# Will this change to a Trainium2 kernel pass its check?

The kernel runs 3 model parts in a row (electra, cnx2, lstm) on the 8 cores of one Trainium2 chip. It is written with Tile and Bass and kept as a source tree under src/, which a build step joins into one file. The check builds it, runs it in the instruction-level simulator with the race detector on, and compares the outputs with a reference. The source before the change passes.

## The change

~~~diff
--- a/src/common/stream.py
+++ b/src/common/stream.py
@@ -7,8 +7,8 @@
     def __init__(self, env):
         self.env, self.at, self.own, self.here = env, 0, 0, {}
         self.ring = [env.tc.alloc_semaphore(f"load{i}") for i in range(RING)]
-    def issue(self, s, loads, queue=None, gate=None):
-        eng = queue or self.env.nc.sync
+    def issue(self, s, loads, gate=None):
+        eng = self.env.nc.sync
         if gate and loads:
             gate[0].hold(eng, gate[1])
         for load in loads:
@@ -17,12 +17,12 @@
             if turn:
                 eng.wait_ge(self.ring[slot], LOADED * turn)
             self.start(s, eng, load, self.ring[slot], LOADED * (turn + 1))
-    def issue_pool(self, s, *groups):
+    def issue_groups(self, s, eng, *groups):
         for group in groups:
             self.own += 1
-            sem = self.env.tc.alloc_semaphore(f"pload{self.own}")
+            sem = self.env.tc.alloc_semaphore(f"own{self.own}")
             for load in group:
-                self.start(s, self.env.nc.gpsimd, load, sem, LOADED * len(group))
+                self.start(s, eng, load, sem, LOADED * len(group))
     def start(self, s, eng, load, sem, count):
         eng.dma_start(out=load.dst, in_=load.src).then_inc(sem, LOADED)
         self.here.setdefault(load.name, []).append((sem, count))
--- a/src/schedule.py
+++ b/src/schedule.py
@@ -11,14 +11,14 @@
 from src.lstm import prepare
 from src.lstm import rows as lrows
 def electra(env, s):
-    issue = env.stream.issue
+    issue, groups = env.stream.issue, env.stream.issue_groups
     x, small = eloads.first(env)
     issue(s, x)
-    issue(s, small, queue=env.nc.scalar)
+    groups(s, env.nc.scalar, small[0:2], small[2:3], small[3:])
     constants.build(env, s, 3072)
     exchange.hello(env, s)
     env.read_core_index("pool")
-    env.stream.issue_pool(s, eloads.residual(env), eloads.rows(env), columns.loads(env, "e_stage", eloads.vectors(env)), cloads.small(env, 0), cloads.small(env, 1), lloads.state(env))
+    groups(s, env.nc.gpsimd, eloads.residual(env), eloads.rows(env), columns.loads(env, "e_stage", eloads.vectors(env)), cloads.small(env, 0), cloads.small(env, 1), lloads.state(env))
     env.stream.hold(env.nc.sync, "e_wv")
     issue(s, eloads.second(env))
     env.read_core_index("sp")
@@ -29,10 +29,10 @@
     rows.between(env, s)
     marks = rows.mix_out(env, s)
     hid = ffn.up(env, s, marks)
-    issue(s, lloads.w_back(env, "act")[30:36], queue=env.nc.scalar)
+    groups(s, env.nc.scalar, lloads.w_back(env, "act")[30:36])
     cprep.cols(env, s, 1, (2, 0))
     prepare.initial(env, s, (2, 1))
-    env.stream.issue_pool(s, lloads.w_back(env, "pool")[36:])
+    groups(s, env.nc.gpsimd, lloads.w_back(env, "pool")[36:])
     cprep.diagonals(env, s, 0, 3, 7)
     leave.turn(env, s, ffn.down(env, s, hid))
     return lloads.w_in(env) + lloads.mlp_small(env) + lloads.mlp(env)
~~~

## Review

The change moves the scalar-queue loads in src/schedule.py from the shared semaphore ring to own semaphores per group. This look asks how src/common/stream.py sets up the ring, counts turns and records what a hold waits on.

~~~text
$ cat -n src/common/stream.py | sed -n '1,60p'
1	RING = 16
2	LOADED = 16
3	class Load:
4	    def __init__(self, name, dst, src):
5	        self.name, self.dst, self.src = name, dst, src
6	class Stream:
7	    def __init__(self, env):
8	        self.env, self.at, self.own, self.here = env, 0, 0, {}
9	        self.ring = [env.tc.alloc_semaphore(f"load{i}") for i in range(RING)]
10	    def issue(self, s, loads, queue=None, gate=None):
11	        eng = queue or self.env.nc.sync
12	        if gate and loads:
13	            gate[0].hold(eng, gate[1])
14	        for load in loads:
15	            slot, turn = self.at % RING, self.at // RING
16	            self.at += 1
17	            if turn:
18	                eng.wait_ge(self.ring[slot], LOADED * turn)
19	            self.start(s, eng, load, self.ring[slot], LOADED * (turn + 1))
20	    def issue_pool(self, s, *groups):
21	        for group in groups:
22	            self.own += 1
23	            sem = self.env.tc.alloc_semaphore(f"pload{self.own}")
24	            for load in group:
25	                self.start(s, self.env.nc.gpsimd, load, sem, LOADED * len(group))
26	    def start(self, s, eng, load, sem, count):
27	        eng.dma_start(out=load.dst, in_=load.src).then_inc(sem, LOADED)
28	        self.here.setdefault(load.name, []).append((sem, count))
29	        s.done_at.setdefault((sem, count), []).append(self.env.arena[load.name][:])
30	    def hold(self, engine, *names, first=None):
31	        for name in names:
32	            last = {sem.num: (sem, count) for sem, count in self.here[name][:first]}
33	            for sem, count in last.values():
34	                engine.wait_ge(sem, count)
~~~

The ring has 16 slots, and each reuse waits for the previous load of that slot, while own groups have no wait. This look asks in which order src/schedule.py issues loads and places the waits between them.

~~~text
$ cat -n src/schedule.py | sed -n '1,75p'
1	from src.cnx2 import layer as cnx2
2	from src.cnx2 import loads as cloads
3	from src.cnx2 import prepare as cprep
4	from src.common import columns, constants, exchange
5	from src.common.lines import section
6	from src.common.map import place
7	from src.electra import attend, ffn, leave, qkv, rows
8	from src.electra import loads as eloads
9	from src.lstm import layer as lstm
10	from src.lstm import loads as lloads
11	from src.lstm import prepare
12	from src.lstm import rows as lrows
13	def electra(env, s):
14	    issue = env.stream.issue
15	    x, small = eloads.first(env)
16	    issue(s, x)
17	    issue(s, small, queue=env.nc.scalar)
18	    constants.build(env, s, 3072)
19	    exchange.hello(env, s)
20	    env.read_core_index("pool")
21	    env.stream.issue_pool(s, eloads.residual(env), eloads.rows(env), columns.loads(env, "e_stage", eloads.vectors(env)), cloads.small(env, 0), cloads.small(env, 1), lloads.state(env))
22	    env.stream.hold(env.nc.sync, "e_wv")
23	    issue(s, eloads.second(env))
24	    env.read_core_index("sp")
25	    qkv.run(env, s)
26	    attend.run(env, s)
27	    issue(s, eloads.third(env) + cloads.weights(env, 0) + cloads.weights(env, 1) + lloads.w_back(env)[0:30] + lloads.initial(env), gate=s.board["e_mixR"][0])
28	    env.read_core_index("act")
29	    rows.between(env, s)
30	    marks = rows.mix_out(env, s)
31	    hid = ffn.up(env, s, marks)
32	    issue(s, lloads.w_back(env, "act")[30:36], queue=env.nc.scalar)
33	    cprep.cols(env, s, 1, (2, 0))
34	    prepare.initial(env, s, (2, 1))
35	    env.stream.issue_pool(s, lloads.w_back(env, "pool")[36:])
36	    cprep.diagonals(env, s, 0, 3, 7)
37	    leave.turn(env, s, ffn.down(env, s, hid))
38	    return lloads.w_in(env) + lloads.mlp_small(env) + lloads.mlp(env)
39	def run(env):
40	    place(env.arena)
41	    constants.identity(env)
42	    with section(env, "main") as s:
43	        left = electra(env, s)
44	        cnx2.run(env, s, left)
45	        posts = lstm.run(env, s, left)
46	        banks = [b[:] for b in env.arena.banks]
47	        for line in (s.pe, s.act, s.dve):
48	            s.done(line, line.n, *banks)
49	    leave.store(env)
50	    lrows.store(env)
51	    for p in posts:
52	        p.store()
~~~

src/schedule.py uses the ring on the scalar queue at lines 17 and 32, and own groups at lines 21 and 35. This look asks how many loads the function first returns in src/electra/loads.py and how they share names.

~~~text
$ cat -n src/electra/loads.py | sed -n '1,80p'
1	from concourse import bass
2	from src.common.stream import Load
3	from src.electra.config import A_ROWS, B_ROWS, HALO, KEEP, WIN
4	def first(env):
5	    a, ins = env.arena, env.ins
6	    x = ins["electra_x"].rearrange("(t p) d -> p t d", p=128)
7	    kp = lambda n: ins[f"electra_w_{n}"].rearrange("(k p) c -> p k c", p=128)
8	    return [Load("e_x", a["e_x"][:, 0:2, :], x[:, 0:2, :]), Load("e_x", a["e_x"][:, 2:5, :], x[:, 2:5, :])], [
9	        Load("e_wqk", a["e_wqk"][:, :, 0:64], kp("q")), Load("e_wqk", a["e_wqk"][:, :, 64:128], kp("k")), Load("e_wv", a["e_wv"][:], kp("v")),
10	        *[Load("e_bqk", a["e_bqk"][64 * i:64 * i + 64, :], ins[f"electra_b_{n}"].unsqueeze(1)) for i, n in enumerate("qk")],
11	        Load("e_bv", a["e_bv"][:], ins["electra_b_v"].unsqueeze(1))]
12	def vectors(env):
13	    return [env.ins[f"electra_{n}"] for n in ("g_a", "b_a", "g_m", "b_m")]
14	def rows(env):
15	    a, ins = env.arena, env.ins
16	    out = [Load("e_vec", a["e_vec"][:, i, :], ins[f"electra_{n}"].partition_broadcast(KEEP)) for i, n in enumerate(("b_o", "g_a", "b_a", "b_down", "g_m", "b_m"))]
17	    return out + [Load("e_brow", a["e_brow"][0:1, :], ins["electra_b_up"].unsqueeze(0))]
18	def second(env):
19	    a, ins = env.arena, env.ins
20	    up = ins["electra_w_up"].rearrange("(k p) c -> p k c", p=128)
21	    return [Load("e_wo", a["e_wo"][:], ins["electra_w_o"].rearrange("(h e) d -> e h d", e=64)),
22	            *[Load("e_wup", a["e_wup"][:, :, 512 * g:512 * g + 512], up[:, :, 512 * g:512 * g + 512]) for g in range(4)]]
23	def residual(env):
24	    x, res, pid = env.ins["electra_x"], env.arena["e_res"], env.pid["pool"]
25	    return [Load("e_res", res[0:WIN - HALO, :], x[bass.ds(pid * B_ROWS + 253, WIN - HALO), :]),
26	            Load("e_res", res[WIN - HALO:WIN, :], x[bass.ds((pid * B_ROWS + 304) % 640, HALO), :]),
27	            Load("e_res", res[WIN:KEEP, :], x[bass.ds(pid * A_ROWS, A_ROWS), :])]
28	def third(env):
29	    a, down = env.arena, env.ins["electra_w_down"].rearrange("(k p) c -> p k c", p=128)
30	    return [Load("e_wdown", a["e_wdown"][:, :, 256 * h:256 * h + 256], down[:, :, 256 * h:256 * h + 256]) for h in range(2)]
~~~

The lines show six small loads, so the group sizes are 2, 1 and 3. Lines 32 and 35 of src/schedule.py take slices of w_back for the scalar and pool queues. This look asks what w_back returns in src/lstm/loads.py, what its second argument changes, and where its destination lies.

~~~text
$ cat -n src/lstm/loads.py | sed -n '1,80p'
1	from concourse import bass
2	from src.common import columns
3	from src.common.stream import Load
4	from src.lstm.config import BATCH, CT, SLOTS, UNITS, V
5	def state(env):
6	    a, ins, u0 = env.arena, env.ins, env.pid["pool"] * UNITS
7	    return [Load("l_h0", a["l_h0"][:], ins["lstm_h0"]),
8	            *[Load("l_c0", a["l_c0"][BATCH * j:BATCH * j + BATCH, :], ins["lstm_c0"][:, bass.ds(u0 + V * j, V)]) for j in range(CT)]]
9	def initial(env):
10	    a, b_in = env.arena, env.ins["lstm_b_in"].rearrange("(g u) -> g u", g=4)[:, bass.ds(env.pid["sp"] * UNITS, UNITS)]
11	    return [Load("l_bin", a["l_bin"][:], b_in.partition_broadcast(128))]
12	def w_in(env):
13	    src = env.ins["lstm_w_in"].rearrange("(k p) (g u) -> p k g u", p=128, g=4)[:, :, :, bass.ds(env.pid["sp"] * UNITS, UNITS)]
14	    return [Load("l_win", env.arena["l_win"][:, 6 * h:6 * h + 6, g, :], src[:, 6 * h:6 * h + 6, g, :]) for g in range(4) for h in range(2)]
15	def w_back(env, queue="sp"):
16	    src = env.ins["lstm_w_back"].rearrange("(r s q) (g u) -> s g r q u", r=8, s=SLOTS, q=16, g=4)[:, :, :, :, bass.ds(env.pid[queue] * UNITS, UNITS)]
17	    return [Load("l_wback", env.arena["l_wback"][:, s, g, :], src[s, g]) for s in range(SLOTS) for g in range(4)]
18	def mlp_small(env):
19	    a, ins = env.arena, env.ins
20	    out = columns.loads(env, "l_stage", [ins[f"lstm_{n}"] for n in ("g_m", "b_m", "b_mup")])
21	    out += [Load("l_bo", a["l_bo"][:], ins["lstm_b_o"].partition_broadcast(128)), Load("l_bmd", a["l_bmd"][:], ins["lstm_b_mdown"].partition_broadcast(128))]
22	    return out
23	def mlp(env):
24	    a, ins = env.arena, env.ins
25	    wo = ins["lstm_w_o"].rearrange("(r s q) c -> s r q c", r=8, s=SLOTS, q=16)
26	    out = [Load("l_wo", a["l_wo"][:, s, :], wo[s]) for s in range(SLOTS)]
27	    up = ins["lstm_w_mup"].rearrange("(k p) c -> p k c", p=128)
28	    out += [Load("l_wmup", a["l_wmup"][:, 3 * h:3 * h + 3, :], up[:, 3 * h:3 * h + 3, :]) for h in range(4)]
29	    down = ins["lstm_w_mdown"].rearrange("(m p) c -> p m c", p=128)
30	    return out + [Load("l_wmdown", a["l_wmdown"][:, m, :], down[:, m, :]) for m in range(3)]
~~~

The destinations of the moved loads come from the arena. src/schedule.py imports place from src/common/map.py. This look asks in which order that file stacks the regions, and which earlier ones lie under the loads that the change moves.

~~~text
$ cat -n src/common/map.py | sed -n '1,70p'
1	from src.cnx2 import plan as cnx2
2	from src.common import constants
3	from src.common.arena import TOTAL
4	from src.electra import plan as electra
5	from src.lstm import plan as lstm
6	def place(a):
7	    small = a.stack(0, constants.PLAN + cnx2.CONSTS + cnx2.SHARED + lstm.CONSTS)
8	    weights = a.stack(small, electra.WEIGHTS)
9	    assert a.stack(small, lstm.MLP + lstm.POST_ROWS) <= weights
10	    kept = a.stack(weights, electra.KEPT + cnx2.MAIL + cnx2.KEPT)
11	    state = a.stack(kept, lstm.STATE)
12	    bridge = a.stack(state, electra.CONSTS + electra.BRIDGE)
13	    work = max(a.stack(bridge, electra.FRONT), a.stack(bridge, electra.BACK), a.stack(state, cnx2.WORK))
14	    cweights = a.stack(work, cnx2.WEIGHTS)
15	    assert a.stack(work, lstm.POST) <= cweights
16	    end = a.stack(cweights, lstm.RECUR + lstm.STORED)
17	    assert end <= TOTAL
~~~

src/common/map.py stacks the recurrent weights after cnx2.WEIGHTS, above the work region, while the electra weights lie low. This look asks what src/electra/plan.py puts into WEIGHTS, KEPT, BRIDGE, FRONT and BACK, so which tiles the moved loads fill.

~~~text
$ cat -n src/electra/plan.py | sed -n '1,24p'
1	from src.common.arena import BF16, F32
2	from src.electra.config import D, E, HEADS, KEEP
3	WEIGHTS = [
4	    ("e_wqk", (128, 4, 128), BF16), ("e_wv", (128, 4, 64), BF16), ("e_wo", (64, HEADS, D), BF16),
5	    ("e_wup", (128, 4, 2048), BF16), ("e_wdown", (128, 16, D), BF16),
6	    ("e_brow", (128, 2048), BF16),
7	]
8	CONSTS = [
9	    ("e_bqk", (128, 1), BF16), ("e_bqk32", (128, 1), F32), ("e_bv", (64, 1), BF16), ("e_bv32", (64, 1), F32),
10	    ("e_vec", (KEEP, 6, D), BF16),
11	    ("e_res", (KEEP, D), BF16), ("e_stage", (16, 128), BF16), ("col_a", (128, 16), F32),
12	]
13	BRIDGE = [
14	    ("e_mixT", (64, 648), BF16), ("e_mixR", (64, HEADS, KEEP), BF16), ("e_x1", (KEEP, D), F32), ("e_bias", (KEEP, D), F32), ("e_mv", (KEEP, 8), F32),
15	]
16	FRONT = [
17	    ("e_x", (128, 5, D), BF16), ("e_xT", (128, 4, 640), BF16), ("e_qT", (64, 640), BF16), ("e_kT", (64, 640), BF16),
18	    ("e_v", (128, 5, E), BF16), ("e_p", (128, 2, 640), BF16), ("e_pT", (128, 2, 5, 128), BF16), ("e_max", (128, 8), F32), ("e_sum", (128, 8), F32),
19	]
20	BACK = [
21	    ("e_t", (KEEP, D), F32), ("e_stats", (KEEP, 24), F32), ("e_nx", (KEEP, D), BF16),
22	    ("e_nT", (128, 4, KEEP), BF16), ("e_hid", (128, 16, KEEP), BF16),
23	]
24	KEPT = [("e_y0", (KEEP, D), BF16), ("e_y0all", (KEEP, HEADS, D), BF16)]
~~~

The work region of src/common/map.py is reused between stages, and src/schedule.py hands the left loads to src/cnx2/layer.py. This look asks what orders those loads there, and what stands ahead of them on the sync queue.

~~~text
$ cat -n src/cnx2/layer.py | sed -n '1,45p'
1	from src.cnx2 import conv, ffn, finish, prepare, response
2	from src.common.exchange import Mail
3	from src.electra import leave
4	from src.lstm import prepare as lstm
5	def run(env, s, loads):
6	    h_mail, y_mail = ([Mail(env, f"c_{n}{h}") for h in range(2)] for n in "hy")
7	    z_mail = Mail(env, "c_z")
8	    def load(n, mail):
9	        env.stream.issue(s, [loads.pop(0) for _ in range(min(n, len(loads)))], gate=(mail.arrived, mail.arrived.n))
10	    s.meet(env.nc.scalar, env.nc.vector)
11	    for b in range(2):
12	        conv.norm(env, s, conv.conv(env, s, b, lambda k: k % 4 if b == 0 else k))
13	        conv.share(env, s, h_mail)
14	        if b == 0:
15	            finish.enter(env, s)
16	        finish.residual(env, s, b)
17	        prepare.fold_up(env, s, b)
18	        if b == 0:
19	            prepare.diagonals(env, s, 1, 0, 2)
20	        load(2 if b == 0 else 5, h_mail[1])
21	        if b == 1:
22	            s.need(env.nc.gpsimd, "c_hall1")
23	            leave.share(env, s)
24	        ffn.up(env, s, b)
25	        response.share(env, s, b, z_mail)
26	        load(2 if b == 0 else 4, z_mail)
27	        if b == 0:
28	            prepare.diagonals(env, s, 1, 2, 4)
29	        else:
30	            lstm.halve(env, s, range(0, 3))
31	        response.scale(env, s)
32	        ffn.down(env, s, b, y_mail)
33	        if b == 0:
34	            prepare.diagonals(env, s, 1, 4, 7)
35	        else:
36	            lstm.halve(env, s, range(3, 6))
37	        finish.add(env, s, b == 1)
38	        load(4 if b == 0 else 0, y_mail[1])
39	    for h in range(2):
40	        s.need(env.nc.gpsimd, f"c_y1{h}")
41	        m = h_mail[h].send(env, env.arena["y1all"][:, h, :, :], env.arena["c_y1"][:, h, :], "repeat", "R p f -> S p R f")
42	        s.note(f"y1all{h}", (h_mail[h].arrived, m))
43	        h_mail[h].close(s, [f"c_hall{h}", "y1all"], [f"c_h{h}", "c_y1"])
44	        y_mail[h].close(s, ["c_recv"], ["c_send"])
45	    z_mail.close(s, ["c_sizes"], ["c_ssq"])
~~~

src/lstm/layer.py issues the rest of the loads. This look asks which gates stand before each of these issues, since the ring positions there move back by twelve after the change.

~~~text
$ cat -n src/lstm/layer.py | sed -n '1,77p'
1	from concourse import mybir
2	from src.common import tables
3	from src.common.exchange import Mail
4	from src.lstm import prepare, rows
5	from src.lstm.config import GROUP, STEPS, XK
6	from src.lstm.post import Post
7	from src.lstm.recur import Recurrence
8	Act = mybir.ActivationFunctionType
9	PLAN = {
10	    4: ["0.project"], 5: ["0.share_x", "0.stats"], 6: ["0.turn"], 7: ["0.up01"], 8: ["0.up2", "1.project"], 9: ["1.share_x", "0.down", "1.stats"],
11	    10: ["0.share_parts", "1.turn", "0.total"], 11: ["0.share_out", "1.up01"],
12	}
13	TAIL = ["2.project", "2.share_x", "1.up2", "1.down", "2.stats", "x 1.share_parts", "2.turn", "2.up", "2.down",
14	        "2.share_parts", "1.total", "1.share_out", "2.total", "2.share_out"]
15	SENDS = ("share_x", "share_parts", "share_out")
16	LOADS = (3, 2, 2, 1, 1)
17	def run(env, s, loads):
18	    mails = {n: Mail(env, f"l_{n}") for n in ("x", "p0", "p1", "o0", "o1", "o2")}
19	    posts, rec = [Post(env, s, g, mails["x"], mails[f"p{g % 2}"], mails[f"o{g}"]) for g in range(3)], Recurrence(env, s)
20	    env.stream.issue(s, [loads.pop(0) for _ in range(6)], gate=s.board["y1all1"][0])
21	    tables.warm(env, s, Act.Sigmoid)
22	    rows.gather(env, s)
23	    for i in range(STEPS):
24	        step(env, s, rec, posts, i)
25	        if i < len(LOADS):
26	            env.stream.issue(s, [loads.pop(0) for _ in range(min(LOADS[i], len(loads)))], gate=(rec.mails[i % 2].arrived, rec.arrived[i + 1]))
27	        if i == 8:
28	            rec.mails[0].arrived.hold(env.nc.sync, rec.arrived[9])
29	    assert not loads
30	    rec.close()
31	    rec.mails[(STEPS - 1) % 2].arrived.hold(env.nc.vector, rec.arrived[STEPS])
32	    posts[2].keep(STEPS - 1)
33	    tables.warm(env, s, Act.Sqrt)
34	    for name in TAIL:
35	        if name.startswith("x "):
36	            s.need(env.nc.gpsimd, "xall2")
37	        stage(posts, name.removeprefix("x "))
38	    return posts
39	def stage(posts, name):
40	    g, what = name.split(".")
41	    getattr(posts[int(g)], what)()
42	def step(env, s, rec, posts, i):
43	    nc, names = env.nc, PLAN.get(i, [])
44	    if i == 0:
45	        env.stream.hold(nc.tensor, "l_bin", "l_wback")
46	        s.need(nc.tensor, "part", "l_start", "l_win")
47	        rec.bias(0)
48	        rec.gates_h(0, stop=False)
49	        s.need(nc.tensor, "y1t_first0")
50	        rec.gates_x(0, range(0, 3))
51	        s.need(nc.tensor, "y1t_first1")
52	        rec.ready = s.pe(rec.gates_x(0, range(3, XK), stop=True))
53	        s.need(nc.tensor, "y1t")
54	    else:
55	        rec.gates_h(i)
56	        for e in (nc.vector, nc.gpsimd):
57	            rec.mails[(i - 1) % 2].arrived.hold(e, rec.arrived[i])
58	        posts[(i - 1) // GROUP].keep(i - 1)
59	    for name in names:
60	        if name.split(".")[1] in SENDS:
61	            stage(posts, name)
62	    rec.cell(i)
63	    if i + 1 < STEPS:
64	        rec.bias(i + 1)
65	        rec.gates_x(i + 1)
66	    rec.share(i)
67	    for name in names:
68	        if name.split(".")[1] not in SENDS:
69	            stage(posts, name)
70	    if i in (0, 1, 2):
71	        rows.turn(env, s, i)
72	    if i in (1, 2, 7):
73	        posts[{1: 0, 2: 1, 7: 2}[i]].residual()
74	    if i == 4:
75	        prepare.mlp_bias(env, s)
76	    if i in (4, 5, 6):
77	        prepare.mlp_gain(env, s, range(4 * (i - 4), 4 * (i - 3)))
~~~

src/schedule.py issues the first loads before qkv.run, and e_wqk, e_bqk, e_wv and e_bv are read later. This look asks which holds in src/electra/qkv.py stand before the reads of the moved tiles.

~~~text
$ cat -n src/electra/qkv.py | sed -n '1,57p'
1	from concourse import mybir
2	from concourse.alu_op_type import AluOpType as Op
3	from src.common.pe import transpose
4	from src.electra.config import TILES
5	Act = mybir.ActivationFunctionType
6	def run(env, s):
7	    nc, a, ident = env.nc, env.arena, env.arena["ident"]
8	    pe, act, dve, hold = s.pe, s.act, s.dve, env.stream.hold
9	    copied, made = [], []
10	    def turn(t):
11	        hold(nc.tensor, "e_x", first=1 if t < 2 else None)
12	        ps = s.take((t % 2, 0))
13	        for k in range(4):
14	            mm = transpose(env, ps[:, 128 * k:128 * k + 128], a["e_x"][:, t, 128 * k:128 * k + 128], ident[:])
15	        mark = pe(mm)
16	        out, src = a["e_xT"][:, :, 128 * t:128 * t + 128], ps[:, 0:512].rearrange("p (k c) -> p k c", k=4)
17	        if t % 2 == 0:
18	            pe.hold(nc.vector, mark)
19	            copied.append((dve, dve(nc.vector.tensor_copy(out=out, in_=src))))
20	        else:
21	            pe.hold(nc.scalar, mark)
22	            copied.append((act, act(nc.scalar.activation(out, src, Act.Copy))))
23	        s.give((t % 2, 0), *copied[t])
24	    def qkv(t):
25	        copied[t][0].hold(nc.tensor, copied[t][1])
26	        cols = slice(128 * t, 128 * t + 128)
27	        qk, v = a.banks[2][:, t // 4, 128 * (t % 4):128 * (t % 4) + 128], a.banks[3][:, 0, 64 * t:64 * t + 64]
28	        for k in range(4):
29	            nc.tensor.matmul(qk, lhsT=a["e_wqk"][:, k, :], rhs=a["e_xT"][:, k, cols], start=k == 0, stop=k == 3)
30	        for k in range(4):
31	            mm = nc.tensor.matmul(v, lhsT=a["e_xT"][:, k, cols], rhs=a["e_wv"][:, k, :], start=k == 0, stop=k == 3)
32	        made.append(pe(mm))
33	    def keep(cols, i, mark):
34	        width = cols.stop - cols.start
35	        pe.hold(nc.vector, mark)
36	        m = dve(nc.vector.tensor_scalar(out=a["e_qT"][:, cols], in0=a.banks[2][0:64, i, 0:width], scalar1=a["e_bqk32"][0:64, :], scalar2=0.125, op0=Op.add, op1=Op.mult))
37	        dve.hold(nc.scalar, m)
38	        s.give((2, i), act, act(nc.scalar.activation(a["e_kT"][:, cols], a.banks[2][64:128, i, 0:width], Act.Identity, bias=a["e_bqk32"][64:128, :])))
39	        return m
40	    turn(0)
41	    hold(nc.tensor, "e_wqk", "e_wv")
42	    for t in range(TILES):
43	        if t + 1 < TILES:
44	            turn(t + 1)
45	        qkv(t)
46	    hold(nc.vector, "e_bqk", "e_bv")
47	    s.note("e_bv32", (dve, dve(nc.vector.tensor_copy(out=a["e_bv32"][:], in_=a["e_bv"][:]))))
48	    dve.hold(nc.vector, dve(nc.vector.tensor_copy(out=a["e_bqk32"][:], in_=a["e_bqk"][:])))
49	    keep(slice(0, 512), 0, made[3])
50	    m = keep(slice(512, 640), 1, made[4])
51	    s.note("e_qk", (dve, m), (act, act.n))
52	    m = dve(nc.vector.tensor_copy(out=a["e_v"][:], in_=a.banks[3][:, 0, 0:320].rearrange("p (t e) -> p t e", t=TILES)))
53	    s.give((3, 0), dve, m)
54	    s.note("e_v", (dve, m))
55	    s.done(pe, made[4], "e_x", "e_wqk", "e_xT", "e_wv")
56	    s.done(dve, dve.n, "e_xT", "e_bqk", "e_bqk32", "e_bv")
57	    s.done(act, act.n, "e_xT", "e_bqk32")
~~~

The late loads write l_wback, and src/common/map.py stacks lstm.MLP over electra.WEIGHTS. This look asks which tiles src/lstm/plan.py places in CONSTS, MLP, STATE, POST and RECUR.

~~~text
$ cat -n src/lstm/plan.py | sed -n '1,23p'
1	from src.common.arena import BF16, F32
2	from src.lstm.config import BATCH, H, MID, ROWS, SLOTS, STEPS, UNITS, V
3	RECUR = [("l_win", (128, SLOTS, 4, UNITS), BF16), ("l_wback", (128, SLOTS, 4, UNITS), BF16)]
4	MLP = [("l_wmup", (128, SLOTS, MID), BF16), ("l_wmdown", (128, 3, H), BF16), ("l_wo", (128, SLOTS, UNITS), BF16)]
5	CONSTS = [
6	    ("l_bin", (128, 4, UNITS), BF16), ("l_bo", (128, UNITS), BF16), ("l_bmd", (128, UNITS), BF16), ("l_stage", (27, 128), BF16),
7	    ("l_col", (128, 27), F32), ("l_colb", (128, 27), BF16), ("l_bmup", (128, 3), F32),
8	]
9	STATE = [
10	    ("l_h0", (BATCH, H), BF16), ("l_h0p", (BATCH, H), BF16), ("l_c0", (128, V), BF16), ("l_hT", (128, STEPS + 1, SLOTS * BATCH), BF16),
11	    ("l_if", (128, 2, 2 * V), F32), ("l_o", (128, 2, V), F32), ("l_gc", (128, 2 * V), F32), ("l_m", (128, 2 * V), F32), ("l_tc", (128, V), F32),
12	    ("l_h", (128, V), BF16), ("l_hs", (V, 2, 128), BF16),
13	]
14	POST_ROWS = [
15	    ("l_y1r", (128, 3, 768), BF16), ("l_tr", (128, SLOTS, ROWS), BF16), ("l_xall", (128, 2, 8, UNITS), BF16), ("l_nT", (128, 2, SLOTS, ROWS), BF16),
16	]
17	POST = [
18	    ("l_xres", (128, 2, UNITS), F32), ("l_xo", (128, 3, UNITS), F32), ("l_xs", (128, UNITS), BF16),
19	    ("l_st", (128, 6), F32), ("l_stall", (128, 2, 8, 6), F32), ("l_mv", (128, 2, 8), F32), ("l_nx", (128, H), BF16),
20	    ("l_hid", (128, 3, ROWS), BF16), ("l_psend", (128, H), BF16), ("l_precv", (128, 3, 8, UNITS), BF16),
21	    ("l_own", (128, UNITS), BF16), ("l_out2", (128, 8, UNITS), BF16),
22	]
23	STORED = [(f"l_out{g}", (128, 8, UNITS), BF16) for g in range(2)]
~~~

Sync lost its ring waits on the scalar loads; left loads keep their gates, and the ring waits for earlier sync loads. The earlier lines show l_wback after cnx2.WEIGHTS and lstm.MLP over electra.WEIGHTS. This look asks which marks in src/electra/ffn.py end the readers of e_wup and e_wdown, and what the scalar engine does before the late l_wback loads.

~~~text
$ cat -n src/electra/ffn.py | sed -n '1,71p'
1	from concourse import mybir
2	from concourse.alu_op_type import AluOpType as Op
3	from src.common import tables
4	from src.common.pe import transpose
5	from src.electra.config import D, KEEP
6	from src.electra.rows import normalize
7	Act = mybir.ActivationFunctionType
8	HALF = D // 2
9	GROUP = 4
10	BANKS = ((3, 0), (3, 1), (1, 0), (1, 1))
11	def up(env, s, marks):
12	    nc, a, ident, col, pe, act, dve = env.nc, env.arena, env.arena["ident"], env.arena["col_a"], s.pe, s.act, s.dve
13	    evac = []
14	    s.need(nc.scalar, "col_a")
15	    for k in range(4):
16	        bank = (1 + k // 2, k % 2)
17	        ps = s.take(bank)[:, 0:KEEP]
18	        dve.hold(nc.tensor, marks[k])
19	        m = pe(transpose(env, ps, a["e_nx"][:, 128 * k:128 * k + 128], ident[0:KEEP, 0:KEEP]))
20	        if k % 2:
21	            pe.hold(nc.scalar, m)
22	            evac.append((act, act(nc.scalar.activation(a["e_nT"][:, k, :], ps, Act.Identity, bias=col[:, 4 + k:5 + k], scale=col[:, k:k + 1]))))
23	        else:
24	            pe.hold(nc.vector, m)
25	            evac.append((dve, dve(nc.vector.tensor_scalar(out=a["e_nT"][:, k, :], in0=ps, scalar1=col[:, k:k + 1], scalar2=col[:, 4 + k:5 + k], op0=Op.mult, op1=Op.add))))
26	        s.give(bank, *evac[k])
27	    tables.warm(env, s, Act.Gelu_apprx_tanh)
28	    for line, m in evac:
29	        line.hold(nc.tensor, m)
30	    env.stream.hold(nc.tensor, "e_brow")
31	    done = []
32	    for g in range(4):
33	        bank = s.take(BANKS[g])
34	        env.stream.hold(nc.tensor, "e_wup", first=g + 1)
35	        for i in range(GROUP):
36	            m, ps = GROUP * g + i, bank[:, 128 * i:128 * i + KEEP]
37	            nc.tensor.matmul(ps, lhsT=a["e_brow"][:, 128 * m:128 * m + 128], rhs=a["ones"][:, 0:KEEP], start=True, stop=False)
38	            for k in range(4):
39	                mm = nc.tensor.matmul(ps, lhsT=a["e_wup"][:, k, 128 * m:128 * m + 128], rhs=a["e_nT"][:, k, :], start=False, stop=k == 3)
40	        mark = pe(mm)
41	        pe.hold(nc.scalar, mark)
42	        src = bank.rearrange("p (i c) -> p i c", i=GROUP)[:, :, 0:KEEP]
43	        done.append(act(nc.scalar.activation(a["e_hid"][:, GROUP * g:GROUP * g + GROUP, :], src, Act.Gelu_apprx_tanh)))
44	        s.give(BANKS[g], act, done[g])
45	    tables.warm(env, s, Act.Sqrt)
46	    s.done(pe, pe.n, "e_wup", "e_brow", "e_nT")
47	    s.done(act, act.n, "e_nT")
48	    s.done(dve, dve.n, "e_nT")
49	    return done
50	def down(env, s, hid):
51	    nc, a, vec, pe, pool = env.nc, env.arena, env.arena["e_vec"], s.pe, s.pool
52	    parts = []
53	    for half in range(2):
54	        env.stream.hold(nc.tensor, "e_wdown", first=half + 1)
55	        ps = s.take((0, half))[0:KEEP, 0:HALF]
56	        for k in range(16):
57	            if half == 0 and k % GROUP == 0:
58	                s.act.hold(nc.tensor, hid[k // GROUP])
59	            mm = nc.tensor.matmul(ps, lhsT=a["e_hid"][:, k, :], rhs=a["e_wdown"][:, k, HALF * half:HALF * half + HALF], start=k == 0, stop=k == 15)
60	        parts.append((ps, pe(mm)))
61	    s.note("e_weights_free", (pe, pe.n))
62	    marks = normalize(env, s, parts, "e_x1")
63	    s.dve.hold(nc.gpsimd, marks[-1])
64	    m = pool(nc.gpsimd.tensor_tensor(out=a["e_y0"][:], in0=a["e_nx"][:], in1=vec[:, 4, :], op=Op.mult))
65	    pool.hold(nc.gpsimd, m)
66	    s.note("e_y0", (pool, pool(nc.gpsimd.tensor_tensor(out=a["e_y0"][:], in0=a["e_y0"][:], in1=vec[:, 5, :], op=Op.add))))
67	    s.done(pe, pe.n, "e_hid", "e_wdown")
68	    s.done(s.act, s.act.n, "e_hid", "e_mv")
69	    s.done(s.dve, s.dve.n, "e_t", "e_stats", "e_mv", "e_nx")
70	    s.done(pool, pool.n, "e_vec", "e_bias", "e_x1", "e_nx", "e_y0")
71	    return marks
~~~

The lines of src/electra/ffn.py show that the tensor engine reads e_wup, e_brow and e_wdown before parts yields marks, and e_y0 follows; they show pe.hold before the scalar activations. Gates in src/cnx2/layer.py name mail arrivals. Still open is the peers' send order.

## Verdict

1. The change takes six small loads and six l_wback loads on the scalar queue off the 16-slot ring. They get own semaphores in groups of 2, 1, 3 and 6; the ring now serves the sync loads.
2. Counts: each load adds 16, and the recorded count is 16 times the group length, so waits ask for 32, 16, 48 and 96, the full sums. A partial sum therefore meets no wait. qkv.py lines 41 and 46 and lstm/layer.py line 45 wait through here, which holds the new pairs; done_at gets the same pairs.
3. Ring: stream.py lines 15 to 19 compute slot, turn and wait together, so shorter numbering stays consistent, and each reuse waits for an earlier load on sync itself. schedule.py line 22 waits for e_wv, issued at line 17. No cycle was found.
4. Lost waits: scalar has no ring wait before l_wback. map.py line 16 stacks RECUR after cweights, beyond the rewound regions, so no earlier tile lies under it. Sync no longer waits for those six loads. Left loads, among them those over electra.WEIGHTS, keep their gates, given in cnx2/layer.py line 9 and in lstm/layer.py lines 20 and 26; the readers read in ffn.py are tensor matmuls ahead of e_y0. That peers send only after these is likely, not read.
5. Outcome: passes.

Forecast: passes.

## The check

~~~text
tile_stack_electra_cnx2_lstm.py: 40 modules, 1539 lines
Relative error of output 0 in the simulator: 4.167e-03
Relative error of output 1 in the simulator: 5.171e-03
Relative error of output 2 in the simulator: 6.150e-03
1 passed
~~~

## What the pass rests on

The check passed with three relative errors between 4.167e-03 and 6.150e-03, so the changed kernel passes as weighed. The full sum per group in src/common/stream.py is the candidate for what safety rests on. This look asks how the libraries describe SemaphoreRace and RaceCondition, to forecast which one a partial sum gives.

~~~text
$ grep -rnE 'SemaphoreRace|RaceCondition' lib/concourse
(library or docs, not printed)
~~~

The grep pointed to lib/concourse/race_detector.pyi, lines 41 to 54 for the classes and line 141 for a docstring that names RaceCondition; SemaphoreRace is a kind of RaceCondition. This look asks what the detector says of a wait that several DMAs can meet.

~~~text
$ cat -n lib/concourse/race_detector.pyi | sed -n '95,170p'
(library or docs, not printed)
~~~

The lines read of race_detector.pyi do not say which name a partial wait gets. The edit lowers only the count recorded for the first own group, e_wqk, from 32 to 16, and leaves done_at whole. Does the wait of the tensor engine then meet either increment?

Both e_wqk loads raise one semaphore by 16 each on the scalar queue, and no wait stands between them. The wait at line 41 of src/electra/qkv.py asks for their full sum, 32, and so proves both landed. With 16 recorded, the wait asks for half of that sum while the matmuls at line 29 read both column halves of e_wqk. The kernel should fail with SemaphoreRace, since different increments can meet the wait.

~~~diff
--- a/src/common/stream.py
+++ b/src/common/stream.py
@@ -25,7 +25,7 @@
                 self.start(s, eng, load, sem, LOADED * len(group))
     def start(self, s, eng, load, sem, count):
         eng.dma_start(out=load.dst, in_=load.src).then_inc(sem, LOADED)
-        self.here.setdefault(load.name, []).append((sem, count))
+        self.here.setdefault(load.name, []).append((sem, LOADED if self.own == 1 else count))
         s.done_at.setdefault((sem, count), []).append(self.env.arena[load.name][:])
     def hold(self, engine, *names, first=None):
         for name in names:
~~~

The build should pass, and the run in the simulator should stop with SemaphoreRace at the tensor engine's wait for 16 on the semaphore own1, because the two e_wqk loads both raise it by 16 each and the wait asks for half of their sum.

~~~text
tile_stack_electra_cnx2_lstm.py: 40 modules, 1539 lines
E   concourse.bass_interp.WorkerRaceCondition: Worker process crashed during simulation: 1 (exit code 1), 2 (exit code 1), 3 (exit code 1), 4 (exit code 1), 5 (exit code 1), 6 (exit code 1), 7 (exit code 1), 8 (exit code 1)
E   Worker 1 raised bass_rust.SemaphoreRace: PE (I-310) waits for semaphore $121 own1 >= 16, which can be met by Activation (I-235) (incremented it to 16) and also by Activation (I-236) (incremented it to 32): on hardware the wait may pass after either.
E   (The other workers' errors are in this exception's `raised`, and on stderr.)
1 failed
~~~

## Why

In src/common/stream.py issue_groups gives each group its own semaphore, and the count recorded for a hold is 16 times the group's length. Both e_wqk loads raise own1 on the scalar queue, and the tensor engine's hold at src/electra/qkv.py line 41 waits for 32 on it. The changed kernel passed. With only the count recorded for this group lowered to 16, worker 1 raised SemaphoreRace: PE waited for own1 >= 16, which either of two Activation increments could meet. This bears out the full count for e_wqk; the runs do not isolate the l_wback loads, the ring numbering or the lost ring waits. The e_wqk wait held where it covered both loads, by one ring slot each before the change and the full sum on own1 after, and failed where either load could meet it.

Read before the verdict: src/common/stream.py:1-60, src/schedule.py:1-75, src/electra/loads.py:1-80, src/lstm/loads.py:1-80, src/common/map.py:1-70, src/electra/plan.py:1-24, src/cnx2/layer.py:1-45, src/lstm/layer.py:1-77, src/electra/qkv.py:1-57, src/lstm/plan.py:1-23, src/electra/ffn.py:1-71.
